# Will this change to a Trainium2 kernel pass its check?

The kernel runs 3 model parts in a row (wan, longf, mobilellm) on the 8 cores of one Trainium2 chip. It is written with Tile and Bass and kept as a source tree under src/, which a build step joins into one file. The check builds it, runs it in the instruction-level simulator with the race detector on, and compares the outputs with a reference. The source before the change passes.

## The change

~~~diff
--- a/src/longf/qkv.py
+++ b/src/longf/qkv.py
@@ -8,8 +8,8 @@
     kit.nc.gpsimd.memset(q[0:64, 1, :], 0.0)
 def over_rows(column, n=c.N):
     return column.unsqueeze(2).to_broadcast([128, column.shape[1], n])
-def gather(kit):
-    nc, x = kit.nc, kit.live["longf.x"]
+def gather(kit, x):
+    nc = kit.nc
     own = kit.sb("longf.x_own", [128, c.KT, c.N], BF16)
     nc.vector.tensor_copy(out=own[:], in_=x)
     kit.cross.gather("longf.x", [(kit.live["longf.xs"][:].rearrange("p r t i -> p r (t i)"),
--- a/src/schedule.py
+++ b/src/schedule.py
@@ -56,7 +56,6 @@
         kit.pid(engine)
     wan_mod.begin(kit)
     columns.begin(kit, "wan", [(f"wan.{n}", f"wan_{n}", t) for n, t in wan_plan.COLUMNS], nc.scalar)
-    kit.stream.run_ahead("wan.mod_in")
     wan_norm_in.begin(kit)
     kit.stream.run_ahead()
     consts.make(kit)
@@ -82,8 +81,10 @@
 def run(tc, ins, outs):
     kit = _open(tc, ins, outs)
     _begin(kit)
+    wan_mod.prepare(kit)
+    norms.tables(kit, kit.live["wan.silu"])
+    kit.in_order()
     wan_mod.first(kit)
-    norms.tables(kit, kit.live["wan.silu"])
     wan_norm_in.run(kit)
     columns.turn(kit, "wan")
     _begin_later(kit)
@@ -105,11 +106,9 @@
     wan_cross.run(kit)
     norm = wan_out.cross_attention(kit)
     kit.in_order()
-    wan_ffn.run(kit, norm)
+    wan_ffn.run(kit, norm, lambda y: longf_qkv.gather(kit, y[:, :longf_config.KT, wan_config.NEXT_FIRST:]))
     kit.in_order()
     norms.tables(kit)
-    kit.live["longf.x"] = kit.live["wan.y"][:, :longf_config.KT, wan_config.NEXT_FIRST:]
-    longf_qkv.gather(kit)
     longf_qkv.run(kit)
     kit.in_order()
     y0 = wan_emit.run(kit)
--- a/src/wan/ffn.py
+++ b/src/wan/ffn.py
@@ -21,7 +21,7 @@
     rows.ins = step.ins
     return hid
 SPEC = ffn.Spec("wan", c.KT, c.OWN, chunks(), _hidden, 4, "acc", resume=True, scale=lambda kit: kit.col["wan.gate2"])
-def run(kit, norm):
+def run(kit, norm, hand_on):
     nc, xT = kit.nc, kit.live["wan.xT"]
     h = kit.sb("wan.h2", [128, c.KT, c.OWN], BF16)
     with by_hand(kit):
@@ -30,10 +30,12 @@
     nc.vector.tensor_tensor(out=extra[:], in0=kit.col["wan.b_down"], in1=gate, op=ALU.mult)
     nc.gpsimd.tensor_tensor(out=xT[:], in0=xT[:], in1=extra[:].unsqueeze(2).to_broadcast([128, c.KT, c.OWN]), op=ALU.add)
     sums = ffn.run(kit, SPEC, h)
-    for t in range(c.KT):
-        nc.vector.scalar_tensor_tensor(out=xT[:, t, :], in0=sums[:, t, :], scalar=gate[:, t:t + 1], in1=xT[:, t, :],
-                                       op0=ALU.mult, op1=ALU.add)
     y, far = kit.sb("wan.y", [128, c.KT, c.OWN], BF16), kit.live["wan.ff_far"]
-    for t in (slice(0, 6), slice(6, 12)):
-        nc.vector.tensor_tensor(out=y[:, t], in0=far[:, t], in1=xT[:, t], op=ALU.add)
+    for half in (slice(0, 6), slice(6, 12)):
+        for t in range(half.start, half.stop):
+            nc.vector.scalar_tensor_tensor(out=xT[:, t, :], in0=sums[:, t, :], scalar=gate[:, t:t + 1], in1=xT[:, t, :],
+                                           op0=ALU.mult, op1=ALU.add)
+        nc.vector.tensor_tensor(out=y[:, half], in0=far[:, half], in1=xT[:, half], op=ALU.add)
+        if not half.start:
+            hand_on(y)
 
--- a/src/wan/mod.py
+++ b/src/wan/mod.py
@@ -17,7 +17,7 @@
     own = kit.sb("wan.mod_own", [128, 3], F32, turn)
     kit.nc.vector.tensor_copy(out=own[:], in_=ps[:])
     return own[:]
-def first(kit):
+def prepare(kit):
     nc, ident = kit.nc, kit.const["ident"]
     ps = kit.ps("small", [128, c.KT], BF16)
     nc.tensor.transpose(ps[:], kit.live["wan.cond"][:], ident[:c.KT, :c.KT])
@@ -29,10 +29,11 @@
     for i in (1, 4):
         at = bias[:, 12 * i:12 * i + 12]
         nc.vector.tensor_single_scalar(out=at, in_=at, scalar=1.0, op=ALU.add)
+def first(kit):
     all_ = kit.live["wan.mod_in"]
     kit.cross.gather("wan.mod_in", [(all_[:], _own(kit, 0, _product(kit, "mod_in", "small")))])
     flat = all_[:].rearrange("p r f -> p (r f)")
-    nc.vector.tensor_tensor(out=flat, in0=flat, in1=bias[:, :24], op=ALU.add)
+    kit.nc.vector.tensor_tensor(out=flat, in0=flat, in1=kit.live["wan.mod_bias"][:, :24], op=ALU.add)
     kit.col |= {"wan.shift1": flat[:, 0:12], "wan.gain1": flat[:, 12:24]}
 def rest(kit):
     all_, ps, pairs = kit.live["wan.mod_rest"], {}, []
--- a/src/wan/plan.py
+++ b/src/wan/plan.py
@@ -30,7 +30,7 @@
 INBOX_2 = [(f"wan.{n}_far", [128, c.KT, c.OWN], BF16, "wan.out", "wan.ffn") for n in ("h", "ff")]
 def buffers():
     tile = 2 * c.KT * 128
-    out = columns.buffers("wan", "begin", "begin", "wan.emit")
+    out = columns.buffers("wan", "begin", "wan.norm", "wan.emit")
     out += [
         Buf("wan.cond", 256, "begin", "wan.mod"), Buf("wan.condT", 32, "wan.mod", "wan.attend"),
         Buf("wan.mod_own", 12, "wan.mod", "wan.attend", 3),
~~~

## Review

The change moves the modulation preparation, drops one run_ahead, hands half of wan.y to the gather early, and shifts a buffer lifetime start from begin to wan.norm. What does src/schedule.py order around these steps?

~~~text
$ cat -n src/schedule.py | sed -n '1,80p'
1	from src.common import columns, consts, exchange, norms, positions
2	from src.common.arena import Arena
3	from src.common.exchange import Exchange
4	from src.common.kit import Kit
5	from src.common.stream import Stream
6	from src.wan import attend as wan_attend
7	from src.wan import config as wan_config
8	from src.wan import cross as wan_cross
9	from src.wan import cross_kv as wan_cross_kv
10	from src.wan import emit as wan_emit
11	from src.wan import ffn as wan_ffn
12	from src.wan import mix as wan_mix
13	from src.wan import mod as wan_mod
14	from src.wan import norm_in as wan_norm_in
15	from src.wan import out_proj as wan_out
16	from src.wan import plan as wan_plan
17	from src.wan import qkv as wan_qkv
18	from src.longf import attend as longf_attend
19	from src.longf import config as longf_config
20	from src.longf import emit as longf_emit
21	from src.longf import ffn as longf_ffn
22	from src.longf import out_proj as longf_out
23	from src.longf import plan as longf_plan
24	from src.longf import qkv as longf_qkv
25	from src.mobilellm import attend as mobile_attend
26	from src.mobilellm import config as mobile_config
27	from src.mobilellm import emit as mobile_emit
28	from src.mobilellm import ffn as mobile_ffn
29	from src.mobilellm import out_proj as mobile_out
30	from src.mobilellm import plan as mobile_plan
31	from src.mobilellm import qkv as mobile_qkv
32	RING_BYTES, LANES = 9 * 12288, 4
33	HOLDS = ("wan.mod_in", "wan.cq2", "mobilellm.q0", "longf.down0", "longf.down1", "mobilellm.gate0")
34	LIMIT = 207 * 1024
35	STAGES = ["begin", "wan.mod", "wan.norm", "wan.qkv", "wan.attend", "wan.mix", "wan.out", "wan.cross", "wan.cout",
36	          "wan.ffn", "longf.qkv", "wan.emit", "longf.attend", "longf.out", "longf.ffn", "mobilellm.norm", "mobilellm.qkv",
37	          "longf.emit", "mobilellm.attend", "mobilellm.out", "mobilellm.ffn", "mobilellm.emit", "end"]
38	def _loads():
39	    out = wan_plan.loads()
40	    at = [load.key for load in out].index("wan.down1") + 1
41	    return out[:at] + mobile_plan.early_loads() + out[at:] + longf_plan.loads() + mobile_plan.loads()
42	def _open(tc, ins, outs):
43	    kit = Kit(tc, tc.nc, {name: t[:] for name, t in ins.items()}, outs)
44	    bufs = [*consts.buffers(), *wan_plan.buffers(), *longf_plan.buffers(), *mobile_plan.buffers(), 
45	            *exchange.buffers(wan_plan.INBOX + wan_plan.INBOX_2 + longf_plan.INBOX + mobile_plan.INBOX)]
46	    bufs += columns.buffers("later", "wan.norm", "wan.out", "mobilellm.ffn")
47	    banks = wan_plan.BANKS | longf_plan.BANKS | mobile_plan.BANKS
48	    kit.arena = Arena(tc, STAGES, bufs, banks, RING_BYTES, LIMIT)
49	    kit.stream = Stream(kit, _loads(), RING_BYTES, LANES, HOLDS)
50	    kit.cross = Exchange(kit)
51	    kit.cross.open(wan_plan.INBOX, [], wan_plan.EXCHANGES)
52	    return kit
53	def _begin(kit):
54	    nc = kit.nc
55	    for engine in (nc.sync, nc.gpsimd):
56	        kit.pid(engine)
57	    wan_mod.begin(kit)
58	    columns.begin(kit, "wan", [(f"wan.{n}", f"wan_{n}", t) for n, t in wan_plan.COLUMNS], nc.scalar)
59	    kit.stream.run_ahead("wan.mod_in")
60	    wan_norm_in.begin(kit)
61	    kit.stream.run_ahead()
62	    consts.make(kit)
63	    positions.half(kit, "wan.half")
64	def _begin_later(kit):
65	    nc = kit.nc
66	    wan_cross_kv.begin(kit)
67	    wan_mix.begin(kit)
68	    later = [(f"longf.{n}", f"longf_{n}", t) for n, t in longf_plan.COLUMNS]
69	    later += [(f"mobilellm.{n}", f"mobilellm_{n}", t) for n, t in mobile_plan.COLUMNS]
70	    columns.begin(kit, "later", later, nc.gpsimd)
71	    columns.begin_pair(kit, "longf.pair_bias", ["longf_b_q", "longf_b_k", "longf_b_v"], longf_config.PAIRS, nc.gpsimd)
72	    positions.begin(kit, "mobilellm", mobile_config.SEGMENTS, 2)
73	    mobile_qkv.begin(kit)
74	def _prepare_later(kit):
75	    columns.turn(kit, "later")
76	    columns.turn_pair(kit, "longf.pair_bias", 3)
77	    longf_qkv.begin(kit)
78	    longf_attend.begin(kit)
79	    positions.causal_mask(kit, "mobilellm", 128)
80	    mobile_qkv.tables(kit)
~~~

The diff moves the turned wan columns from begin to wan.norm and leaves the stages of src/schedule.py lines 35 to 37 alone. What memory does columns.buffers place for each argument, and which code writes it in src/common/columns.py?

~~~text
$ cat -n src/common/columns.py | sed -n '1,60p'
1	import concourse.bass as bass
2	from src.common import loads
3	from src.common.arena import Buf
4	from src.common.kit import BF16, F32
5	def buffers(name, first, turned, last):
6	    return [Buf(f"{name}.rows", 256, first, turned), Buf(f"{name}.cols", 512, turned, last)]
7	def begin(kit, name, vectors, engine):
8	    rows, at, moves = kit.sb(f"{name}.rows", [128, 128], BF16), 0, []
9	    if any(kit.ins[source].shape[0] % 128 for _, source, _ in vectors):
10	        kit.nc.vector.memset(rows[:], 0.0)
11	    for _, source, n in vectors:
12	        vector, full = kit.ins[source], kit.ins[source].shape[0] // 128
13	        moves.append((rows[at:at + full, :], vector[:128 * full].rearrange("(t p) -> t p", p=128)))
14	        if full < n:
15	            moves.append((rows[at + full:at + n, :vector.shape[0] - 128 * full], vector[128 * full:].unsqueeze(0)))
16	        at += n
17	    loads.start(kit, engine, f"{name}.rows", rows, moves)
18	    kit.live[f"{name}.vectors"] = vectors
19	def turn(kit, name):
20	    vectors, at = kit.live[f"{name}.vectors"], 0
21	    cols = kit.sb(f"{name}.cols", [128, 128], F32)
22	    for key, _, n in vectors:
23	        kit.col[key] = cols[:, at:at + n]
24	        at += n
25	    turn_rows(kit, kit.live[f"{name}.rows"], cols, at)
26	def turn_rows(kit, rows, cols, count):
27	    ps = kit.ps("small", [128, count], BF16)
28	    kit.nc.tensor.transpose(ps[:], rows[:count, :], kit.const["ident"][:count, :count])
29	    kit.nc.vector.tensor_copy(out=cols[:, :count], in_=ps[:])
30	def begin_pair(kit, name, sources, pairs, engine):
31	    rows, at = kit.sb(f"{name}_rows", [128, 128], BF16), bass.ds(kit.pid(engine) % pairs * 128, 128)
32	    loads.start(kit, engine, name, rows, [(rows[i:i + 1, :], kit.ins[s][at].unsqueeze(0)) for i, s in enumerate(sources)])
33	def turn_pair(kit, name, count):
34	    turn_rows(kit, kit.live[f"{name}_rows"], kit.sb(name, [128, count], F32), count)
~~~

columns.turn allocates wan.cols at line 21 of src/common/columns.py and fills it at line 29, while rows live until the same stage: columns.buffers in line 6 gives wan.rows the span begin to wan.norm and wan.cols the span from there. How does src/common/arena.py place buffers and decide stage overlap?

~~~text
$ cat -n src/common/arena.py | sed -n '1,80p'
1	from contextlib import ExitStack
2	from dataclasses import dataclass
3	import concourse.bass as bass
4	from src.common.kit import F32
5	BANK = 2048
6	GRAIN = 32
7	@dataclass(frozen=True)
8	class Buf:
9	    name: str
10	    bytes: int
11	    first: str
12	    last: str
13	    copies: int = 1
14	    @property
15	    def slot(self):
16	        return -(-self.bytes // GRAIN) * GRAIN
17	def place(stages, bufs, base):
18	    at = {name: i for i, name in enumerate(stages)}
19	    done, out = [], {}
20	    for b in sorted(bufs, key=lambda b: (at[b.first], -b.slot * b.copies)):
21	        lo, hi, size = at[b.first], at[b.last], b.slot * b.copies
22	        assert lo <= hi, b
23	        busy = sorted((o, o + n) for o, n, x, y in done if not (y < lo or hi < x))
24	        spot = base
25	        for start, end in busy:
26	            if spot + size <= start:
27	                break
28	            spot = max(spot, end)
29	        done.append((spot, size, lo, hi))
30	        out[b.name] = spot
31	    return out, max(o + n for o, n, _, _ in done)
32	class Arena:
33	    def __init__(self, tc, stages, bufs, banks, ring_bytes, limit):
34	        self.bufs = {b.name: b for b in bufs}
35	        assert len(self.bufs) == len(bufs), "two buffers of one name"
36	        self.at, top = place(stages, bufs, ring_bytes)
37	        assert top <= limit, f"the plan needs {top} bytes per partition, {limit} are there"
38	        self.top, self.banks, self.turns = top, banks, dict.fromkeys(banks, 0)
39	        self.stack = ExitStack()
40	        self.sbuf = self.stack.enter_context(tc.tile_pool(name="arena", bufs=1))
41	        self.psum = self.stack.enter_context(tc.tile_pool(name="banks", bufs=1, space=bass.MemoryType.PSUM))
42	        self.count = 0
43	    def close(self):
44	        self.stack.close()
45	    def _name(self, name):
46	        self.count += 1
47	        return f"{name.replace('.', '_')}_{self.count}"
48	    def sb(self, name, shape, dtype, turn=0):
49	        b = self.bufs[name]
50	        return self.raw(name, shape, dtype, self.at[name] + turn % b.copies * b.slot, b.bytes)
51	    def raw(self, name, shape, dtype, offset, room):
52	        size = (4 if dtype == F32 else 2)
53	        for n in shape[1:]:
54	            size *= n
55	        assert size <= room, f"{name}: {size} bytes do not fit into {room}"
56	        name = self._name(name)
57	        return self.sbuf.tile(list(shape), dtype, offset=offset, name=name, tag=name)
58	    def ps(self, group, shape, dtype=F32):
59	        size = (4 if dtype == F32 else 2)
60	        for n in shape[1:]:
61	            size *= n
62	        run = -(-size // BANK)
63	        ring = self.banks[group]
64	        turn = self.turns[group]
65	        if turn % len(ring) + run > len(ring):
66	            turn += len(ring) - turn % len(ring)
67	        first = ring[turn % len(ring)]
68	        self.turns[group] = turn + run
69	        name = self._name("ps_" + group)
70	        return self.psum.tile(list(shape), dtype, offset=first * BANK, name=name, tag=name)
~~~

Those lines show that place in src/common/arena.py lines 17 to 31 shares bytes by stage. Hazards: wan.rows and mod tiles sharing, the half slice. Which buffers does src/wan/plan.py list?

~~~text
$ cat -n src/wan/plan.py | sed -n '1,75p'
1	from src.common import columns, norms
2	from src.common.arena import Buf
3	from src.common.kit import BF16, F32
4	from src.common.stream import my_columns, rows
5	from src.wan import config as c
6	COLUMNS = [("b_q", 3), ("b_k", 3), ("g_qn", 3), ("g_kn", 3), ("b_v", 3), ("b_ck", 3), ("g_ckn", 3),
7	           ("g_cqn", 3), ("b_o", 12), ("b_cq", 12), ("b_co", 12), ("b_cv", 12), ("b_up", 18), ("b_down", 12)]
8	BANKS = {"mm": (0, 1, 2), "tr": (3, 4), "st": (5,), "small": (6, 7), "xt": (0, 1, 2, 3, 4, 5), "sc": (0, 1, 2, 3),
9	         "tp": (4, 5), "mix": (6,), "gap": (7,), "acc": (2, 3, 4, 5, 6, 7), "up": (0, 1)}
10	def chunks():
11	    widths = [min(128, c.FF_HERE - at) for at in range(0, c.FF_HERE, 128)]
12	    return [widths[i:i + c.FF_CHUNK] for i in range(0, len(widths), c.FF_CHUNK)]
13	def loads():
14	    out = [my_columns("wan.mod_in", "wan_w_mod", c.KT, 0, 384)]
15	    out += [rows(f"wan.{n}", f"wan_w_{n}", 0, c.KT, 0, 384) for n in ("k", "q", "v", "ck", "cv")]
16	    out += [my_columns(f"wan.mod_rest{i}", "wan_w_mod", c.KT, 3072 * (i + 1), 384) for i in range(2)]
17	    out += [rows(f"wan.{n}{i}", f"wan_w_{n}", 0, c.KT, 512 * i, 512) for n in ("o", "cq", "co") for i in range(3)]
18	    for i, widths in enumerate(chunks()):
19	        t = c.FF_CHUNK * i
20	        out.append(rows(f"wan.up{i}", "wan_w_up", 0, c.KT, 128 * t, sum(widths)))
21	        out.append(rows(f"wan.down{i}", "wan_w_down", t, len(widths), 0, c.D, widths[-1]))
22	    return out
23	INBOX = [("wan.mod_in", [128, 8, 3], F32, "begin", "wan.norm"), ("wan.mod_rest", [128, 2, 8, 3], F32, "begin", "wan.emit"),
24	         ("wan.ck", [128, 8, 3, 128], BF16, "begin", "wan.cross"),
25	         ("wan.cv", [128, 8, 384], BF16, "begin", "wan.cross"), ("wan.ck_ssqs", [128, 4, 2, 128], F32, "begin", "wan.out"),
26	         ("wan.ssqs_k", [128, 8, 4], F32, "begin", "wan.qkv"), ("wan.ssqs_q", [128, 8, 4], F32, "begin", "wan.attend"), ("wan.kT_far", [128, 3, 512], BF16, "begin", "wan.attend"),
27	         ("wan.v_far", [128, 4, 384], BF16, "begin", "wan.attend"), ("wan.mixes", [128, 8, 3, 64], BF16, "begin", "wan.out")]
28	EXCHANGES = ["wan.mod_in", "wan.mod_rest", "wan.ckv", "wan.ssq_k", "wan.ssq_q", "wan.swap_k", "wan.swap_v", "wan.mix"]
29	STAGE = [("wan.stage", [8, c.OWN, c.D])]
30	INBOX_2 = [(f"wan.{n}_far", [128, c.KT, c.OWN], BF16, "wan.out", "wan.ffn") for n in ("h", "ff")]
31	def buffers():
32	    tile = 2 * c.KT * 128
33	    out = columns.buffers("wan", "begin", "begin", "wan.emit")
34	    out += [
35	        Buf("wan.cond", 256, "begin", "wan.mod"), Buf("wan.condT", 32, "wan.mod", "wan.attend"),
36	        Buf("wan.mod_own", 12, "wan.mod", "wan.attend", 3),
37	        Buf("wan.mod_bias_rows", 256, "begin", "wan.mod"), Buf("wan.mod_bias", 288, "wan.mod", "wan.out"),
38	        Buf("wan.mem", 3072, "wan.norm", "wan.qkv"), Buf("wan.memT", tile, "wan.qkv", "wan.attend"),
39	        Buf("wan.ck_own", 768, "wan.qkv", "wan.mix"), Buf("wan.cv_own", 768, "wan.qkv", "wan.mix"),
40	        Buf("wan.ck_sq", 256, "wan.attend", "wan.attend", 3), Buf("wan.ck_ssq", 512, "wan.attend", "wan.mix"),
41	        Buf("wan.ck_gain", 12, "wan.qkv", "wan.attend"),
42	        Buf("wan.ck_rstd", 1024, "wan.mix", "wan.cross"),
43	        Buf("wan.xrow", 3072, "begin", "wan.norm", 4), Buf("wan.xhat", 3072, "wan.norm", "wan.norm", 2),
44	        Buf("wan.bn", 96, "wan.norm", "wan.norm", 4), Buf("wan.hT", 4 * tile, "wan.norm", "wan.qkv"),
45	        Buf("wan.trig_rows", 512, "begin", "wan.norm", 2), Buf("wan.trig_twice", 1024, "wan.norm", "wan.norm", 2),
46	        Buf("wan.cos", 1024, "wan.norm", "wan.qkv"), Buf("wan.sin", 1024, "wan.norm", "wan.qkv"),
47	        Buf("wan.pre", 1024, "wan.qkv", "wan.qkv", 3), Buf("wan.sq", 1024, "wan.qkv", "wan.qkv", 3),
48	        Buf("wan.rope.a", 2048, "wan.qkv", "wan.qkv", 2), Buf("wan.rope.b", 2048, "wan.qkv", "wan.qkv", 2),
49	        Buf("wan.qT", 3072, "wan.qkv", "wan.attend"), Buf("wan.kT", 3072, "wan.qkv", "wan.attend"),
50	        Buf("wan.v", 3072, "wan.qkv", "wan.attend"), Buf("wan.ssq_k", 16, "wan.qkv", "wan.attend"), Buf("wan.ssq_q", 16, "wan.qkv", "wan.attend"),
51	        Buf("wan.half", 4, "begin", "wan.attend"),
52	        Buf("wan.ssq_sum", 48, "wan.qkv", "wan.attend", 2),
53	        Buf("wan.rstd_k", 16, "wan.qkv", "wan.qkv"), Buf("wan.rstd_q", 16, "wan.attend", "wan.attend"), Buf("wan.diag", 512, "wan.qkv", "wan.qkv", 2),
54	        Buf("wan.small", 16, "wan.attend", "wan.attend", 4), Buf("wan.p", 2048, "wan.attend", "wan.attend", 3),
55	        Buf("wan.pT", 8192, "wan.attend", "wan.attend", 2), Buf("wan.mix", 3072, "wan.attend", "wan.mix"),
56	        Buf("wan.xown", 3072, "wan.norm", "wan.mix"), Buf("wan.bias_o", 48, "wan.mix", "wan.out"),
57	        Buf("wan.xT", 2 * tile, "wan.mix", "wan.emit"), Buf("wan.xb", tile, "wan.out", "wan.cross"),
58	        Buf("wan.cqT", tile, "wan.cross", "wan.cross"), Buf("wan.cq_sq", tile, "wan.cross", "wan.cross"),
59	        Buf("wan.cq_rstd", 4, "wan.cross", "wan.cross"),
60	        Buf("wan.cs.small", 16, "wan.cross", "wan.cross", 4), Buf("wan.cp", 1024, "wan.cross", "wan.cross", 3),
61	        Buf("wan.cpT", 1024, "wan.cross", "wan.cross", 3), Buf("wan.cmix", tile, "wan.cross", "wan.cout"),
62	        Buf("wan.h2", tile, "wan.ffn", "wan.ffn"), Buf("wan.hid_own", 1024, "wan.ffn", "wan.ffn", 3), Buf("wan.hid_far", 1024, "wan.ffn", "wan.ffn", 3),
63	        Buf("wan.ff_out", 2 * c.KT * c.OWN, "wan.ffn", "wan.emit"),
64	        Buf("wan.bias_down", 48, "wan.ffn", "wan.ffn"),
65	        Buf("wan.y", tile, "wan.ffn", "longf.out"), Buf("wan.yrow", 3072, "wan.emit", "mobilellm.norm"),
66	    ]
67	    return out + norms.buffers("wan.n2", c.KT, c.OWN, "wan.cout", "wan.ffn")
~~~

The place of longf.x_own depends on the buffers placed before it whose lives touch its own, and src/longf/plan.py holds several of them. Which sizes and spans does that file give?

~~~text
$ cat -n src/longf/plan.py | sed -n '1,60p'
1	from src.common import norms
2	from src.common.arena import Buf
3	from src.common.kit import BF16
4	from src.common.stream import pair_columns, rows
5	from src.longf import config as c
6	COLUMNS = [("b_o", 6), ("g_a", 6), ("b_a", 6), ("b_up", 24), ("b_down", 6), ("g_m", 6), ("b_m", 6)]
7	BANKS = {"lmm": (0, 1, 2), "lqkv": (0, 1, 2, 3), "lsc": (0, 1), "ltp": (2, 3), "lmix": (4, 5, 6, 7), "lacc": (6, 7),
8	         "lup": (0, 1, 2, 3)}
9	def chunks():
10	    return [[128] * c.FF_CHUNK for _ in range(c.FF // 128 // c.FF_CHUNK)]
11	def loads():
12	    out = [pair_columns("longf.qkv", ["longf_w_q", "longf_w_k", "longf_w_v"], c.KT, c.PAIRS),
13	           rows("longf.o", "longf_w_o", 0, c.KT, 0, c.D)]
14	    for i in range(len(chunks())):
15	        out.append(rows(f"longf.up{i}", "longf_w_up", 0, c.KT, 128 * c.FF_CHUNK * i, 128 * c.FF_CHUNK))
16	        out.append(rows(f"longf.down{i}", "longf_w_down", c.FF_CHUNK * i, c.FF_CHUNK, 0, c.D))
17	    return out
18	INBOX = [("longf.xs", [128, 8, c.KT, c.N], BF16, "wan.out", "longf.qkv"), ("longf.mixes", [128, 8, c.N], BF16, "wan.out", "longf.out")]
19	STAGE = [("longf.stage", [8, c.N, c.D])]
20	def buffers():
21	    tile = 2 * c.KT * c.N
22	    return [
23	        Buf("longf.masks", 512, "wan.out", "longf.attend"), Buf("longf.q", 4 * c.ROWS, "wan.out", "longf.attend"),
24	        Buf("longf.pair_bias_rows", 256, "wan.norm", "wan.out"), Buf("longf.pair_bias", 12, "wan.out", "longf.attend"),
25	        Buf("longf.x_own", tile, "longf.qkv", "longf.out"),
26	        Buf("longf.k", 2 * c.ROWS, "longf.qkv", "longf.attend"), Buf("longf.vT", 2 * c.ROWS, "longf.qkv", "longf.qkv"),
27	        Buf("longf.v", 2 * c.ROWS, "longf.qkv", "longf.attend"),
28	        Buf("longf.small", 16, "longf.attend", "longf.attend", 4), Buf("longf.p", 768, "longf.attend", "longf.attend", 3),
29	        Buf("longf.pT", 768, "longf.attend", "longf.attend", 3), Buf("longf.mix", 16 * c.N, "longf.attend", "longf.ffn"),
30	        Buf("longf.res", 2 * tile, "longf.qkv", "longf.ffn"), Buf("longf.x1", tile, "longf.out", "longf.ffn"),
31	        Buf("longf.hid_own", 2 * c.FF_CHUNK * c.N, "longf.ffn", "longf.ffn", 3),
32	        Buf("longf.y", tile, "longf.ffn", "mobilellm.out"), Buf("longf.yrow", 2 * c.D, "longf.emit", "mobilellm.ffn"),
33	    ] + norms.buffers("longf.n1", c.KT, c.N, "longf.out", "longf.out") + norms.buffers("longf.n2", c.KT, c.N, "longf.ffn", "longf.ffn")
~~~

longf.x_own at src/longf/plan.py line 25 begins at longf.qkv, though it would now be allocated in wan.ffn. Its place depends on the buffers placed before it whose lives touch longf.qkv to longf.out. The fourth list that src/schedule.py line 44 hands to the arena comes from src/mobilellm/plan.py. Which buffers there begin at or before longf.qkv, with which sizes and spans?

~~~text
$ cat -n src/mobilellm/plan.py | sed -n '1,70p'
1	from dataclasses import replace
2	from src.common.arena import Buf
3	from src.common.kit import BF16
4	from src.common.stream import Load, rows
5	from src.mobilellm import config as c
6	COLUMNS = [("g_a", 9), ("g_m", 9)]
7	BANKS = {"bmm": (0, 1, 2), "bsc": (0, 1, 2, 3), "btp": (4, 5), "bmix": (6, 7), "bacc": (4, 5, 6, 7), "bup": (0, 1, 2, 3)}
8	def _out_rows(j):
9	    def parts(kit):
10	        w, n = kit.ins["mobilellm_w_o"], c.PER * c.E
11	        return [(slice(64 * b, 64 * b + 64), slice(0, c.PER),
12	                 w[(2 * j + b) * n:(2 * j + b + 1) * n, :].rearrange("(g e) c -> e g c", e=c.E)) for b in range(2)]
13	    return Load(f"mobilellm.o{j}", (128, c.PER, c.D), parts)
14	def chunks():
15	    return [[128] * c.FF_CHUNK for _ in range(c.FF_HERE // 128 // c.FF_CHUNK)]
16	EARLY = ("k", "v", "q0")
17	def early_loads():
18	    out = [rows(f"mobilellm.{n}", f"mobilellm_w_{n}", 0, c.KT, 0, 384) for n in ("k", "v")]
19	    out.append(rows("mobilellm.q0", "mobilellm_w_q", 0, c.KT, 0, 384))
20	    return [replace(load, buffer=f"mobilellm.w_{n}") for load, n in zip(out, EARLY)]
21	def loads():
22	    out = [rows(f"mobilellm.q{j}", "mobilellm_w_q", 0, c.KT, 384 * j, 384) for j in (1, 2)]
23	    out += [_out_rows(j) for j in range(c.PAIRS)]
24	    for i in range(len(chunks())):
25	        out += [rows(f"mobilellm.{n}{i}", f"mobilellm_w_{n}", 0, c.KT, 128 * c.FF_CHUNK * i, 128 * c.FF_CHUNK) for n in ("gate", "up")]
26	        out.append(rows(f"mobilellm.down{i}", "mobilellm_w_down", c.FF_CHUNK * i, c.FF_CHUNK, 0, c.D))
27	    return out
28	INBOX = [("mobilellm.kT", [128, 8, 3, c.N], BF16, "wan.out", "mobilellm.attend"),
29	         ("mobilellm.v", [128, 9, 384], BF16, "wan.out", "mobilellm.attend")]
30	INBOX += [(f"mobilellm.{n}_far", [128, c.KT, c.N], BF16, "wan.out", "mobilellm.ffn") for n in ("h", "ff")]
31	STAGE = [("mobilellm.stage", [8, c.N, c.D])]
32	def buffers():
33	    tile, six = 2 * c.KT * c.N, 2 * c.HAVE * c.N
34	    return [Buf(f"mobilellm.w_{n}", 2 * c.KT * 384, "wan.cout", "mobilellm.qkv") for n in EARLY] + [
35	        Buf("mobilellm.kpos", 4 * c.KEYS, "wan.norm", "wan.out"), Buf("mobilellm.qpos", 4, "wan.norm", "wan.out"),
36	        Buf("mobilellm.mask", 2 * c.KEYS, "wan.out", "mobilellm.attend"),
37	        Buf("mobilellm.trig_rows", 2 * 64, "wan.norm", "wan.out", 2), Buf("mobilellm.trig_wide", 256, "wan.out", "wan.out", 2),
38	        Buf("mobilellm.cos", 2 * c.N, "wan.out", "mobilellm.qkv"), Buf("mobilellm.sin", 2 * c.N, "wan.out", "mobilellm.qkv"),
39	        Buf("mobilellm.n1.xb", six, "mobilellm.norm", "mobilellm.norm"), Buf("mobilellm.n1.rstd", 4 * c.N, "mobilellm.norm", "mobilellm.norm"),
40	        Buf("mobilellm.xs", 2 * six, "mobilellm.norm", "mobilellm.norm"), Buf("mobilellm.h", tile, "mobilellm.norm", "mobilellm.qkv"),
41	        Buf("mobilellm.pre", 2 * 3 * c.N, "mobilellm.qkv", "mobilellm.qkv", 4),
42	        Buf("mobilellm.rope.a", 4 * 3 * c.N, "mobilellm.qkv", "mobilellm.qkv", 2),
43	        Buf("mobilellm.rope.b", 4 * 3 * c.N, "mobilellm.qkv", "mobilellm.qkv", 2),
44	        Buf("mobilellm.k_own", 2 * 3 * c.N, "mobilellm.qkv", "mobilellm.out"), Buf("mobilellm.v_own", 768, "mobilellm.qkv", "mobilellm.out"),
45	        Buf("mobilellm.q", 2 * tile, "wan.out", "mobilellm.attend"), Buf("mobilellm.wq", 2 * c.KT * 384, "mobilellm.qkv", "mobilellm.qkv", 2),
46	        Buf("mobilellm.small", 16, "mobilellm.attend", "mobilellm.attend", 4),
47	        Buf("mobilellm.p", 2 * c.KEYS, "mobilellm.attend", "mobilellm.attend", 3),
48	        Buf("mobilellm.pT", 2 * c.KEYS, "mobilellm.attend", "mobilellm.attend", 3),
49	        Buf("mobilellm.mix", tile, "mobilellm.attend", "mobilellm.out"),
50	        Buf("mobilellm.x1", 2 * tile, "mobilellm.out", "mobilellm.ffn"),
51	        Buf("mobilellm.n2.xb", tile, "mobilellm.ffn", "mobilellm.ffn"), Buf("mobilellm.n2.rstd", 4 * c.N, "mobilellm.ffn", "mobilellm.ffn"),
52	        Buf("mobilellm.xs2", 2 * tile, "mobilellm.ffn", "mobilellm.ffn"), Buf("mobilellm.h2", tile, "mobilellm.ffn", "mobilellm.ffn"),
53	        Buf("mobilellm.act", 4 * c.FF_CHUNK * c.N, "mobilellm.ffn", "mobilellm.ffn", 2),
54	        Buf("mobilellm.hid_own", 2 * c.FF_CHUNK * c.N, "mobilellm.ffn", "mobilellm.ffn", 3),
55	        Buf("mobilellm.hid_far", 2 * c.FF_CHUNK * c.N, "mobilellm.ffn", "mobilellm.ffn", 3), Buf("mobilellm.ff_out", tile, "mobilellm.ffn", "mobilellm.emit"),
56	        Buf("mobilellm.y", tile, "mobilellm.ffn", "mobilellm.emit"), Buf("mobilellm.yrow", 2 * c.D, "mobilellm.emit", "mobilellm.emit"),
57	    ]
~~~

Buffer sizes need the constants. What do the constants for Longformer hold, and is KT there at most 6?

~~~text
$ grep -rnE '^[A-Z].* = ' src/longf/config.py
1:D = 768
2:KT = D // 128
3:PAIRS = 6
4:E = 64
5:ROWS = 640
6:TILES = ROWS // 128
7:FF = 3072
8:FF_CHUNK = 8
9:EPS = 1e-5
10:SCALE = 0.125
11:SEGMENTS = ((0, 16), (128, 48), (512, 16))
12:N = 80
13:NEXT_FIRST = 16
~~~

The Longformer constants come with their own listing; the MobileLLM sizes such as KT, N and KEYS also enter buffers that lie in memory at wan.ffn. Which values does the config file give?

~~~text
$ grep -rnE '^[A-Z].* = ' src/mobilellm/config.py
1:D = 1152
2:KT = D // 128
3:HAVE = 6
4:E = 64
5:PAIRS = 3
6:PER = 3
7:FF_HERE = 3072 // 2
8:FF_CHUNK = 6
9:EPS = 1e-6
10:SCALE = 0.125
11:SEGMENTS = ((0, 48), (384, 16))
12:N = 64
13:KEYS = 8 * N
~~~

The order of reads and writes in wan.ffn bears on whether a tile that longf.x_own displaces is still in use. What does src/wan/ffn.py allocate and use after the sums, before the change?

~~~text
$ cat -n src/wan/ffn.py | sed -n '1,45p'
1	from src.common import ffn
2	from src.common.kit import ACT, ALU, BF16, F32
3	from src.common.matmul import chain
4	from src.common.pipeline import Section, by_hand
5	from src.wan import config as c
6	from src.wan.plan import chunks
7	def _hidden(kit, rows, i, w):
8	    nc, bias = kit.nc, kit.col["wan.b_up"]
9	    hid, first = kit.sb(f"wan.hid_{rows.which}", [128, c.FF_CHUNK, c.OWN], BF16, i), sum(len(x) for x in chunks()[:i])
10	    ps = kit.ps("up", [128, c.FF_CHUNK, c.OWN])
11	    with Section(kit, f"wan.up{i}.{rows.which}") as step:
12	        for f, width in enumerate(chunks()[i]):
13	            at = 128 * f
14	            ins = chain(nc, ps[:width, f, :], [(w["up"][:, t, at:at + width], rows.h[:, t, :]) for t in range(c.KT)])
15	        step.mark("pe", ins, [w["up"], rows.h])
16	        step.wait(nc.scalar, "pe")
17	        for f, width in enumerate(chunks()[i]):
18	            col = bias[:width, first + f:first + f + 1]
19	            ins = nc.scalar.activation(out=hid[:width, f, :], in_=ps[:width, f, :], func=ACT.Gelu_apprx_tanh, bias=col)
20	        step.mark("act", ins, [ps, hid, kit.live["wan.cols"]])
21	    rows.ins = step.ins
22	    return hid
23	SPEC = ffn.Spec("wan", c.KT, c.OWN, chunks(), _hidden, 4, "acc", resume=True, scale=lambda kit: kit.col["wan.gate2"])
24	def run(kit, norm):
25	    nc, xT = kit.nc, kit.live["wan.xT"]
26	    h = kit.sb("wan.h2", [128, c.KT, c.OWN], BF16)
27	    with by_hand(kit):
28	        norm.finish(c.EPS, kit.col["wan.gain2"], kit.col["wan.shift2"], [h])
29	    gate, extra = kit.col["wan.gate2"], kit.sb("wan.bias_down", [128, c.KT], F32)
30	    nc.vector.tensor_tensor(out=extra[:], in0=kit.col["wan.b_down"], in1=gate, op=ALU.mult)
31	    nc.gpsimd.tensor_tensor(out=xT[:], in0=xT[:], in1=extra[:].unsqueeze(2).to_broadcast([128, c.KT, c.OWN]), op=ALU.add)
32	    sums = ffn.run(kit, SPEC, h)
33	    for t in range(c.KT):
34	        nc.vector.scalar_tensor_tensor(out=xT[:, t, :], in0=sums[:, t, :], scalar=gate[:, t:t + 1], in1=xT[:, t, :],
35	                                       op0=ALU.mult, op1=ALU.add)
36	    y, far = kit.sb("wan.y", [128, c.KT, c.OWN], BF16), kit.live["wan.ff_far"]
37	    for t in (slice(0, 6), slice(6, 12)):
38	        nc.vector.tensor_tensor(out=y[:, t], in0=far[:, t], in1=xT[:, t], op=ALU.add)
~~~

Line 32 of src/wan/ffn.py calls the shared ffn.run, whose sums the lines after it read. What does src/common/ffn.py do with ff_swap, ff_out, ff_far and the accumulators?

~~~text
$ cat -n src/common/ffn.py | sed -n '30,100p'
30	        return steps + [(0, 0, count - 1)]
31	    steps, last = [(1, 0, 0), (1, 0, 1), (0, 0, 0), (1, 1, 0), (1, 1, 1), (0, 1, 0)], count - 1
32	    for i in range(2, count):
33	        steps += [(1, 0, i), (1, 1, i)]
34	        steps += [(0, 0, i - 1), (0, 1, i - 1)] if i < last else [(0, 1, i - 1), (0, 1, i), (0, 0, i - 1), (0, 0, i)]
35	    return steps if count > 2 else steps + [(0, 1, last), (0, 0, last)]
36	def _down(kit, spec, rows, w, i):
37	    hid, last = rows.hid.pop(i), len(spec.chunks) - 1
38	    with Section(kit, f"{spec.name}.down{i}.{rows.which}") as step:
39	        for f, width in enumerate(spec.chunks[i]):
40	            for t in range(spec.tiles):
41	                ins = part(kit.nc, rows.sums[:, t, :], w[:width, f, 128 * t:128 * t + 128], hid[:width, f, :],
42	                           i == 0 and f == 0 and t % spec.per_bank == 0, i == last and f == len(spec.chunks[i]) - 1)
43	        step.mark("pe", ins, [w, hid, rows.sums])
44	def run(kit, spec, h, behind=(None, None)):
45	    name, stream = spec.name, kit.stream
46	    own, far = Rows("own", h, kit.ps(spec.acc, [128, spec.tiles, spec.n])), None
47	    if spec.pair:
48	        kit.cross.swap(f"{name}.h_swap", [_flat_pair(kit, f"{name}.h_far", h)])
49	        far = Rows("far", kit.live[f"{name}.h_far"], kit.ps(spec.acc, [128, spec.tiles, spec.n]))
50	    if behind[0]:
51	        behind[0]()
52	    weights, steps = {}, order(len(spec.chunks), spec.pair)
53	    left = {(up, i): 1 + spec.pair for up, _, i in steps}
54	    with by_hand(kit):
55	        for up, is_far, i in steps:
56	            rows = far if is_far else own
57	            if up:
58	                if not is_far:
59	                    weights[i] = {k: stream.take(f"{name}.{k}{i}", keep=True) for k in _keys(stream, name, i)}
60	                rows.hid[i] = spec.hidden(kit, rows, i, weights[i])
61	                if spec.resume and not is_far and i == 0:
62	                    stream.resume(rows.ins)
63	            else:
64	                _down(kit, spec, rows, weights[i]["down"], i)
65	                if is_far and i == len(spec.chunks) - 1:
66	                    _send(kit, spec, far)
67	                    if behind[1]:
68	                        behind[1]()
69	            left[up, i] -= 1
70	            if not left[up, i]:
71	                for k in weights[i]:
72	                    if (k != "down") == bool(up):
73	                        stream.free(f"{name}.{k}{i}")
74	    if not spec.pair and behind[1]:
75	        behind[1]()
76	    return own.sums
77	def _keys(stream, name, i):
78	    return [k for k in ("gate", "up", "down") if stream.has(f"{name}.{k}{i}")]
79	def _flat_pair(kit, far, own):
80	    return tuple(x[:].rearrange("p a b -> p (a b)") for x in (kit.live[far], own))
81	def _send(kit, spec, far):
82	    out = kit.sb(f"{spec.name}.ff_out", [128, spec.tiles, spec.n], BF16)
83	    scale = spec.scale(kit) if spec.scale else None
84	    step = 1 if spec.scale else spec.per_bank
85	    for i, t in enumerate(range(0, spec.tiles, step)):
86	        at = slice(t, min(t + step, spec.tiles))
87	        by = {"scale": scale[:, at]} if spec.scale else {}
88	        if i % 2:
89	            kit.nc.scalar.activation(out=out[:, at], in_=far.sums[:, at], func=ACT.Copy, **by)
90	        elif spec.scale:
91	            kit.nc.vector.tensor_scalar_mul(out=out[:, at], in0=far.sums[:, at], scalar1=scale[:, at])
92	        else:
93	            kit.nc.vector.tensor_copy(out=out[:, at], in_=far.sums[:, at])
94	    kit.cross.swap(f"{spec.name}.ff_swap", [_flat_pair(kit, f"{spec.name}.ff_far", out)])
~~~

With the change, the lines at wan/ffn.py 33 to 38 still read xT and ff_far after the first half, and longf.x_own may be placed on ff_far, whose stage ends at wan.ffn in plan.py line 30. Constant sizes are missing. What do src/common/consts.py buffers hold and what does make allocate?

~~~text
$ cat -n src/common/consts.py | sed -n '1,45p'
1	from src.common.arena import Buf
2	from src.common.kit import ALU, BF16, F32
3	FIRST, LAST = "begin", "end"
4	EPS = (1e-6, 1e-5)
5	def buffers():
6	    sizes = {"ident": 256, "ident32": 512, "ones": 256, "ones32": 512, "turn_pairs": 256, "turn_halves": 256, "eps": 8}
7	    return [Buf(f"const.{n}", b, FIRST, LAST) for n, b in sizes.items()]
8	def _mark(nc, view, pattern, base, fill):
9	    nc.gpsimd.affine_select(out=view, in_=view, pattern=pattern, compare_op=ALU.not_equal, fill=fill,
10	                            base=base, channel_multiplier=1)
11	def make(kit):
12	    nc = kit.nc
13	    for name, dtype in (("ident", BF16), ("ident32", F32)):
14	        t = kit.sb(f"const.{name}", [128, 128], dtype)
15	        nc.gpsimd.memset(t[:], 0.0)
16	        _mark(nc, t[:], [[-1, 128]], 0, 1.0)
17	        kit.const[name] = t
18	    for name, dtype in (("ones", BF16), ("ones32", F32)):
19	        t = kit.sb(f"const.{name}", [128, 128], dtype)
20	        nc.gpsimd.memset(t[:], 1.0)
21	        kit.const[name] = t
22	    t = kit.sb("const.eps", [128, 2], F32)
23	    for i, eps in enumerate(EPS):
24	        nc.gpsimd.memset(t[:, i:i + 1], eps)
25	        kit.const[f"eps{eps}"] = t[:, i:i + 1]
26	    t = kit.sb("const.turn_pairs", [128, 64, 2], BF16)
27	    nc.gpsimd.memset(t[:], 0.0)
28	    _mark(nc, t[:, :, 0], [[-2, 64]], -1, -1.0)
29	    _mark(nc, t[:, :, 1], [[-2, 64]], 0, 1.0)
30	    kit.const["turn_pairs"] = t
31	    t = kit.sb("const.turn_halves", [128, 2, 2, 32], BF16)
32	    nc.gpsimd.memset(t[:], 0.0)
33	    for a in range(2):
34	        _mark(nc, t[:, a, 0, :], [[-1, 32]], -64 * a - 32, -1.0)
35	        _mark(nc, t[:, a, 1, :], [[-1, 32]], -64 * a, 1.0)
36	    kit.const["turn_halves"] = t
~~~

Consts live from begin to end. By first fit, longf.x_own lands 28672 bytes above the ring, on wan.h_far. Its copy and send stand in gather. What else do src/longf/qkv.py lines 1 to 60 read or allocate around xs and x_own?

~~~text
$ cat -n src/longf/qkv.py | sed -n '1,60p'
1	from src.common.kit import ACT, ALU, BF16, F32
2	from src.common.matmul import chain
3	from src.common.pipeline import by_hand
4	from src.longf import config as c
5	def begin(kit):
6	    q = kit.sb("longf.q", [128, 2, c.ROWS], BF16)
7	    kit.nc.gpsimd.memset(q[64:128, 0, :], 0.0)
8	    kit.nc.gpsimd.memset(q[0:64, 1, :], 0.0)
9	def over_rows(column, n=c.N):
10	    return column.unsqueeze(2).to_broadcast([128, column.shape[1], n])
11	def gather(kit):
12	    nc, x = kit.nc, kit.live["longf.x"]
13	    own = kit.sb("longf.x_own", [128, c.KT, c.N], BF16)
14	    nc.vector.tensor_copy(out=own[:], in_=x)
15	    kit.cross.gather("longf.x", [(kit.live["longf.xs"][:].rearrange("p r t i -> p r (t i)"),
16	                                  own[:].rearrange("p t i -> p (t i)"))])
17	    res = kit.sb("longf.res", [128, c.KT, c.N], F32)
18	    nc.gpsimd.tensor_tensor(out=res[:], in0=x, in1=over_rows(kit.col["longf.b_o"]), op=ALU.add)
19	def _project(kit, w, which):
20	    nc, xs = kit.nc, kit.live["longf.xs"]
21	    ps, at = kit.ps("lqkv", [128, 2, 512]), 0
22	    for bank, col, (first, n) in zip((0, 0, 1), (0, 128, 0), c.SEGMENTS):
23	        chain(nc, ps[:, bank, col:col + 8 * n], [(w[:, which, t, :], xs[:, :, t, at:at + n]) for t in range(c.KT)])
24	        at += n
25	    return [(slice(0, 512), ps[:, 0, :]), (slice(512, 640), ps[:, 1, :128])]
26	def run(kit):
27	    nc, w, bias = kit.nc, kit.stream.take("longf.qkv"), kit.live["longf.pair_bias"]
28	    q, k, vT = kit.live["longf.q"], kit.sb("longf.k", [128, c.ROWS], BF16), kit.sb("longf.vT", [128, c.ROWS], BF16)
29	    v = kit.sb("longf.v", [128, c.TILES, 128], BF16)
30	    with by_hand(kit):
31	        for at, ps in _project(kit, w, 1):
32	            arrived = nc.scalar.activation(out=k[:, at], in_=ps, func=ACT.Identity, bias=bias[:, 1:2])
33	        kit.stream.resume(arrived)
34	        for at, ps in _project(kit, w, 0):
35	            for b in range(2):
36	                e = slice(64 * b, 64 * b + 64)
37	                nc.vector.tensor_scalar(out=q[e, b, at], in0=ps[e], scalar1=bias[e, 0:1], scalar2=c.SCALE,
38	                                        op0=ALU.add, op1=ALU.mult)
39	        for at, ps in _project(kit, w, 2):
40	            nc.scalar.copy(out=vT[:, at], in_=ps)
41	        ps = kit.ps("ltp", [128, c.TILES, 128], BF16)
42	        for t in range(c.TILES):
43	            nc.tensor.transpose(ps[:, t, :], vT[:, 128 * t:128 * t + 128], kit.const["ident"][:])
44	        nc.vector.tensor_copy(out=v[:], in_=ps[:])
~~~

gather also writes longf.res on gpsimd, and its place above the ring is an ended wan.n2 tile. No located hazard fires.

## Verdict

1. The new in_order keeps preparation ahead of the mod_in gather. Before, wan.rows (256 bytes) ended at begin, so a small tile of stage wan.mod could lie there; one written ahead of the in_order would wait for columns.turn, which reads rows after it: a cycle. With rows kept to wan.norm, the wan.mod tiles start at 42336 above the ring, after every begin tile: no cycle. wan.cols (512) takes 41216 to 41728, from wan.cond, last read in prepare, and wan.mod_bias_rows.
2. longf.x_own and longf.res are now written in wan.ffn though planned from longf.qkv. This weighs most. First fit gives res 7392 to 9312, on a wan.n2 tile, finished in norm.finish; k and vT, v precede x_own, which takes 28672 to 29632, on wan.h_far (28672 to 31744), not wan.ff_far (31744 to 34816). In the steps of src/common/ffn.py lines 31 to 35 the last matmuls of the sums stand behind those that read h_far, so no later reader is awaited.
3. The first six tiles of y cover longf KT = 6; the second half writes other tiles.
4. longf.xs is reserved from wan.out. Likely passes; layout sums by hand remain the weakest step.

Forecast: passes.

## The check

~~~text
tile_stack_wan_longf_mobilellm.py: 45 modules, 1862 lines
Relative error of output 0 in the simulator: 2.248e-03
Relative error of output 1 in the simulator: 4.395e-03
Relative error of output 2 in the simulator: 5.137e-03
1 passed
~~~

## What the pass rests on

The check passed, with relative errors of 2.248e-03, 4.395e-03 and 5.137e-03. wan.mod_own is written in first, behind the new barrier, so wan.condT, written in prepare, is the tile that the longer life of wan.rows protects. Does the build still order the kernel if that life ends at begin again?

The life of wan.rows to wan.norm keeps wan.mod tiles off its bytes. If it ends at begin, first fit leaves its 256 bytes free: wan.mod_bias (288) does not fit, wan.mod_own (96) comes first and wan.condT (32) next. The Silu in prepare writes condT and must wait for the last use of rows, the transpose in columns.turn. The new in_order is traced between the Silu and that transpose, so Tile's scheduler should find a deadlock at the build.

~~~diff
--- a/src/wan/plan.py
+++ b/src/wan/plan.py
@@ -30,7 +30,7 @@
 INBOX_2 = [(f"wan.{n}_far", [128, c.KT, c.OWN], BF16, "wan.out", "wan.ffn") for n in ("h", "ff")]
 def buffers():
     tile = 2 * c.KT * 128
-    out = columns.buffers("wan", "begin", "wan.norm", "wan.emit")
+    out = columns.buffers("wan", "begin", "begin", "wan.emit")
     out += [
         Buf("wan.cond", 256, "begin", "wan.mod"), Buf("wan.condT", 32, "wan.mod", "wan.attend"),
         Buf("wan.mod_own", 12, "wan.mod", "wan.attend", 3),
~~~

Deadlock at the build: the scheduler likely reports that wan_condT waits for a tile slot which wan_rows holds until the transpose behind the barrier; the 8 cores never run.

~~~text
tile_stack_wan_longf_mobilellm.py: 45 modules, 1862 lines
E   concourse.bass_interp.DeadlockException: Deadlock detected!
E   Tile wan_condT_30_225 (needed by I-226, InstActivation from src/wan/mod.py:25) is waiting for a slot of tag 'wan_condT_30' (without tag= or offset=, a tile's tag is its name) of pool 'arena' (bufs=1); live tiles on the bytes of that tag's free slots: wan_rows_13_127.
E   If tiles on the same bytes must be live at the same time, give one of them other bytes, for example with offset= or a larger ring window.
Core 0 deadlocked waiting for tile slot wan_condT_30_225 (space=SB, bytes=4096, tag=Some("wan_condT_30_arena_95")) in I-226
(cores stuck: [0]; every core's waits and its program are in check.log)
1 failed
~~~

## Why

In src/wan/plan.py the change keeps wan.rows until wan.norm, so wan.condT, written by the Silu in prepare (src/wan/mod.py), gets other bytes. columns.turn transposes wan.rows behind the new in_order. With that plan line put back, which ends wan.rows at begin and also starts wan.cols there, the build stopped: wan_condT, needed by the activation at src/wan/mod.py:25, waited for a slot on bytes where wan_rows was live. That run isolates neither the barrier's share nor the move of wan.cols, and no run tested the early longf.x_own copy apart.

In these runs, wan.rows ending at begin held without a barrier between the Silu and the transpose and failed with one, while the version with the barrier passed with wan.rows living to wan.norm.

Read before the verdict: src/schedule.py:1-80, src/common/columns.py:1-60, src/common/arena.py:1-80, src/wan/plan.py:1-75, src/longf/plan.py:1-60, src/mobilellm/plan.py:1-70, src/wan/ffn.py:1-45, src/common/ffn.py:30-100, src/common/consts.py:1-45, src/longf/qkv.py:1-60.
